# Will this change to a Trainium2 kernel pass its check?

The kernel runs 3 model parts in a row (gemma, jetmoe, whisper) on the 8 cores of one Trainium2 chip. It is written with Tile and Bass and kept as a source tree under src/, which a build step joins into one file. The check builds it, runs it in the instruction-level simulator with the race detector on, and compares the outputs with a reference. The source before the change passes.

## The change

~~~diff
--- a/src/common/arena.py
+++ b/src/common/arena.py
@@ -36,12 +36,12 @@
     def _tag(self, name):
         self.made += 1
         return f"{name}_{self.made}"
-    def tile(self, name, shape, dtype, part=0, parts=1):
+    def tile(self, name, shape, dtype, part=0, parts=1, at=0):
         offset, size = self.at[name]
         step = size // parts // 32 * 32
-        assert size_of(shape, dtype) <= step, (name, shape, step)
+        assert at % 32 == 0 and at + size_of(shape, dtype) <= step, (name, shape, step)
         tag = self._tag(name)
-        return self.pool.tile(list(shape), dtype, name=tag, tag=tag, offset=offset + part * step)
+        return self.pool.tile(list(shape), dtype, name=tag, tag=tag, offset=offset + part * step + at)
     def raw(self, name, offset, shape, dtype):
         tag = self._tag(name)
         return self.pool.tile(list(shape), dtype, name=tag, tag=tag, offset=offset)
--- a/src/common/norms.py
+++ b/src/common/norms.py
@@ -14,12 +14,13 @@
 def layer_norm(nc, consts, stats, x, pieces, out, eps):
     rows = x.shape[0]
     for i, (lo, hi) in enumerate(pieces):
-        nc.vector.bn_stats(out=stats[:, 6 * i : 6 * i + 6], in_=x[:, lo:hi])
+        read = nc.vector.bn_stats(out=stats[:, 6 * i : 6 * i + 6], in_=x[:, lo:hi])
     mean, var, scale = (stats[:, k : k + 1] for k in (18, 19, 20))
     nc.vector.bn_aggr(out=stats[:, 18:20], in_=stats[:, : 6 * len(pieces)])
     nc.vector.tensor_scalar(scale, var, eps, None, op0=ALU.add)
     nc.gpsimd.tensor_tensor(out=scale, in0=scale, in1=consts.neghalf[:rows, :], op=ALU.pow)
     nc.vector.tensor_scalar(out, x, mean, scale, op0=ALU.subtract, op1=ALU.mult)
+    return read
 def pair_sum(nc, arena, consts, bank, part):
     total = arena.bank(bank, [128, 1], F32)
     nc.tensor.matmul(total[:], consts.pair[:], part, start=True, stop=True)
--- a/src/common/reduce.py
+++ b/src/common/reduce.py
@@ -5,11 +5,11 @@
     return min(SPLIT, width - h * SPLIT)
 def parts_of(width, h):
     return [(i, i * STEP, min(STEP, half_width(width, h) - i * STEP)) for i in range(3)]
-def buffers(layer, first, last):
-    return [(f"{layer}_send", 3 * SPLIT * 2, first, last), (f"{layer}_recv", 2 * BLOCKS * SPLIT * 2, first, last)]
+def buffers(layer, first, last, sends=3):
+    return [(f"{layer}_send", sends * SPLIT * 2, first, last), (f"{layer}_recv", 2 * BLOCKS * SPLIT * 2, first, last)]
 class RowSums:
-    def __init__(self, kit, layer, width):
-        self.kit, self.layer, self.width = kit, layer, width
+    def __init__(self, kit, layer, width, sends=3):
+        self.kit, self.layer, self.width, self.sends = kit, layer, width, sends
         self.recv = {}
         for j in range(BLOCKS):
             for h in range(2):
@@ -19,7 +19,7 @@
     def open(self, *others):
         self.kit.exchange.open([*self.recv.values(), *others], len(self.recv) + 2 * len(others))
     def send_tile(self, j, h):
-        return self.kit.arena.tile(f"{self.layer}_send", [P, half_width(self.width, h)], BF16, part=(2 * j + h) % 3, parts=3)
+        return self.kit.arena.tile(f"{self.layer}_send", [P, half_width(self.width, h)], BF16, part=(2 * j + h) % self.sends, parts=self.sends)
     def send(self, j, h, rows):
         self.kit.exchange.scatter(self.recv[j, h][:], rows[:], "R (S p) f -> S (R p) f")
     def fold(self, steps, banks, first=True, last=True):
--- a/src/common/stream.py
+++ b/src/common/stream.py
@@ -1,15 +1,15 @@
 from src.common.order import behind
 from src.common.types import BF16, P
-RING_BYTES = 104 * 1024
+RING_BYTES = 100 * 1024
 class Load:
     def __init__(self, name, source, chunks, cols, rows=P, parts=None, home=None):
         self.name, self.chunks, self.cols, self.home = name, chunks, cols, home
         self.parts = parts or [(lambda t: t[:rows], source)]
         self.bytes = chunks * cols * 2
-def blocked(name, w, first, chunks, cols=None, rows=P):
+def blocked(name, w, first, chunks, cols=None, rows=P, home=None):
     lo, hi = cols or (0, w.shape[-1])
     source = w[first * rows : (first + chunks) * rows, lo:hi].rearrange("(c p) n -> p c n", p=rows)
-    return Load(name, source, chunks, hi - lo, rows)
+    return Load(name, source, chunks, hi - lo, rows, home=home)
 def striped(name, w, first, chunks, cols=None, base=0, count=None, home=None):
     lo, hi = cols or (0, w.shape[-1])
     count = count or w.shape[0] // P
--- a/src/gemma/attention.py
+++ b/src/gemma/attention.py
@@ -6,7 +6,7 @@
 class Attention:
     def __init__(self, kit):
         self.kit = kit
-        self.sums = RowSums(kit, "g_o", D)
+        self.sums = RowSums(kit, "g_o", D, 4)
         self.evac = Evacuate(kit.nc, "av")
         self.s, self.p = {}, {}
     def run(self):
--- a/src/gemma/finish.py
+++ b/src/gemma/finish.py
@@ -5,13 +5,14 @@
 from src.gemma.config import D
 NEXT_D, NEXT_EPS = 2048, 1e-5
 LEAD = 2
-PIECES = [(i, h) for i in range(3) for h in range(2)]
+PIECES = [(0, 0, 640), (1, 0, 512), (0, 640, 1152), (1, 512, 1152)]
 def open_gather(kit):
-    every = {}
-    for k, (i, h) in enumerate(PIECES):
-        lead = LEAD if k == 0 else 0
-        every[i, h] = kit.arena.tile("x3_all", [P, 4, lead + STEP], BF16, part=k, parts=6)
-    kit.exchange.open(list(every.values()))
+    every, at = [], 0
+    for k, (_, lo, hi) in enumerate(PIECES):
+        n = hi - lo + (LEAD if k == 0 else 0)
+        every.append(kit.arena.tile("x3_all", [P, 4, n], BF16, at=at))
+        at += -(-n * 8 // 32) * 32
+    kit.exchange.open(every)
     kit.keep(x3_all=every)
 def finish(kit):
     nc, arena = kit.nc, kit.arena
@@ -30,14 +31,14 @@
     total = norms.pair_sum(nc, arena, kit.consts, 4, small[:, 5:6])
     norms.rstd(nc, kit.consts, small[:, 6:7], total[:], NEXT_D, NEXT_EPS)
     norms.split_float(nc, x3[:, 0:1], x3[:, 1:2], small[:, 6:7])
-    for k, (i, h) in enumerate(PIECES):
+    for k, (h, lo, hi) in enumerate(PIECES):
         lead = LEAD if k == 0 else 0
-        send = x3[64 * h : 64 * h + 64, LEAD + i * STEP - lead : LEAD + (i + 1) * STEP]
-        kit.exchange.gather(kit["x3_all"][i, h][:], send, "R (j p) f -> S (R p) j f", {"j": 4})
+        send = x3[64 * h : 64 * h + 64, LEAD + lo - lead : LEAD + hi]
+        kit.exchange.gather(kit["x3_all"][k][:], send, "R (j p) f -> S (R p) j f", {"j": 4})
     kit.keep(x3=rows)
 def store(kit):
     out = kit.outs[0].rearrange("(j p) d -> p j d", p=P)
-    for (i, h), piece in kit["x3_all"].items():
-        lo = h * SPLIT + i * STEP
-        kit.nc.sync.dma_start(out=out[:, :, lo : lo + STEP], in_=piece[:, :, -STEP:])
+    for (h, lo, hi), piece in zip(PIECES, kit["x3_all"]):
+        first = h * SPLIT + lo
+        kit.nc.sync.dma_start(out=out[:, :, first : first + hi - lo], in_=piece[:, :, lo - hi :])
 
--- a/src/gemma/front.py
+++ b/src/gemma/front.py
@@ -14,15 +14,20 @@
         for t, x in enumerate(kit["g_x"]):
             nc.tensor.transpose(flipped[:, t * P : (t + 1) * P], x[:].rearrange("t (p c) -> t c p", c=DC)[:, c, :], kit.consts.ident[:])
         self.evac.scaled(self.hT[:, c, :], flipped[:], kit["g_ga"][:, c : c + 1])
-    def stats(self, t):
+    def stats(self, step):
         kit, nc = self.kit, self.kit.nc
-        if t == 0:
+        if step == 0:
             kit.keep(g_stats=kit.arena.tile("g_stats", [P, 8], F32), g_diag=kit.arena.tile("g_diag", [P, 4, P], F32))
-        stats, junk = kit["g_stats"], kit.arena.tile("g_junk", [P, D], BF16)
-        total, scale = stats[:, t : t + 1], stats[:, 4 + t : 5 + t]
-        norms.sum_squares(nc, (nc.scalar, nc.vector)[t % 2], junk[:], kit["g_x"][t][:], total)
-        norms.rstd(nc, kit.consts, scale, total, D, EPS)
-        nc.vector.tensor_scalar(kit["g_diag"][:, t, :], kit.consts.ident[:], scale, None, op0=ALU.mult)
+        stats = kit["g_stats"]
+        for t in (2 * (step // 3), 2 * (step // 3) + 1):
+            total, scale = stats[:, t : t + 1], stats[:, 4 + t : 5 + t]
+            if step % 3 == 0:
+                junk = kit.arena.tile("g_junk", [P, D], BF16)
+                norms.sum_squares(nc, (nc.scalar, nc.vector)[t % 2], junk[:], kit["g_x"][t][:], total)
+            elif step % 3 == 1:
+                norms.rstd(nc, kit.consts, scale, total, D, EPS)
+            else:
+                nc.vector.tensor_scalar(kit["g_diag"][:, t, :], kit.consts.ident[:], scale, None, op0=ALU.mult)
     def tables(self):
         kit, nc, arena = self.kit, self.kit.nc, self.kit.arena
         scales = arena.bank(7, [P, 4, P])
--- a/src/gemma/mlp.py
+++ b/src/gemma/mlp.py
@@ -9,12 +9,15 @@
     hidT = arena.tile("g_hidT", [P, FC, 4, CORES, 16], BF16)
     for m0 in range(0, FC, 3):
         banks = [arena.bank(i, [P, CORES, 4, 16]) for i in (0, 1, 2, 3, 5, 6)]
-        order = [(g, i) for g in range(3) for i in range(6)] if m0 == 0 else [(g, i) for i in (0, 3, 1, 4, 2, 5) for g in range(3)]
+        by_piece = [(g, i) for g in range(3) for i in range(6)]
+        order = [(g, i) for i in (0, 3, 1, 4, 2, 5) for g in range(3)] if m0 == 3 else by_piece
         for g, i in order:
             name, m = ("gate", "up")[i // 3], m0 + i % 3
             w = [stream.take(f"g_{name}{g}{half}") for half in range(2)]
             pairs = [(w[k // 3][:, k % 3, m * P : (m + 1) * P], h[g][:, :, k, :]) for k in range(6)]
             last = group(nc, banks[i][:].rearrange("p r j x -> p r (j x)"), pairs, start=g == 0, stop=g == 2)
+            if m0 == 6 and i == 5:
+                stream.free(*[f"g_{n}{g}{half}" for n in ("gate", "up") for half in range(2)])
         if m0 == 0:
             stream.resume(last)
         for i in range(3):
@@ -22,7 +25,6 @@
             nc.scalar.activation(out=act[:], in_=banks[i][:], func=AF.Gelu_apprx_tanh)
             out = hidT[:, m0 + i].rearrange("p j r x -> p r j x")
             nc.vector.tensor_tensor(out, act[:], banks[3 + i][:], op=ALU.mult)
-    stream.free(*[f"g_{n}{g}{half}" for n in ("gate", "up") for g in range(3) for half in range(2)])
     kit.keep(g_hidT=hidT)
 def down(kit):
     nc, arena, stream, hidT = kit.nc, kit.arena, kit.stream, kit["g_hidT"]
@@ -46,5 +48,4 @@
     finish.open_gather(kit)
     kit.fill()
     kit.keep(g_d=sums.fold([(k // 2, k % 2) for k in range(4, 8)], (5, 6, 7), first=False))
-    stream.resume(sums.last)
 
--- a/src/gemma/plan.py
+++ b/src/gemma/plan.py
@@ -33,7 +33,7 @@
     ("g_ga2_bf", SPLIT * 2, "g_qkv", "g_fold"),
     ("g_gm2", SPLIT * 4, "g_up", "g_out"),
     ("g_gm2_bf", SPLIT * 2, "g_qkv", "g_up"),
-    *buffers("g_o", "g_attn", "g_fold"),
+    *buffers("g_o", "g_attn", "g_fold", 4),
     ("g_x2", SPLIT * 4, "g_post", "g_out"),
     ("g_y", SPLIT * 4, "g_post", "g_post"),
     ("g_h2", SPLIT * 2, "g_post", "g_post"),
--- a/src/gemma/qkv.py
+++ b/src/gemma/qkv.py
@@ -3,6 +3,7 @@
 from src.gemma.config import DC, E, T
 from src.gemma.front import Front
 AHEAD = 2
+STATS = (4, 6, 8, 10, 12, 14)
 def project(kit):
     nc, arena, stream = kit.nc, kit.arena, kit.stream
     kit.keep(g_ga=kit.vectors.ready("g_ga", 1.0))
@@ -18,9 +19,9 @@
             front.flip(c)
         if c >= AHEAD:
             products(c - AHEAD)
-        if 4 <= c < 8:
-            front.stats(c - 4)
-        if c == 14:
+        if c in STATS:
+            front.stats(STATS.index(c))
+        if c == 16:
             front.tables()
     stream.free("g_k0", "g_q0", "g_k1", "g_q1")
     kT, qT = (arena.tile(n, [P, 2, T], BF16) for n in ("g_kT", "g_qT"))
--- a/src/gemma/setup.py
+++ b/src/gemma/setup.py
@@ -6,7 +6,7 @@
     nc, x = kit.nc, kit.ins["gemma_x"]
     tiles = [kit.arena.tile(f"g_in{t}", [P, D], BF16) for t in range(4)]
     for t in range(4):
-        nc.sync.dma_start(out=tiles[t][:], in_=x[t * P : (t + 1) * P, :])
+        (nc.sync, nc.scalar)[t % 2].dma_start(out=tiles[t][:], in_=x[t * P : (t + 1) * P, :])
     kit.keep(g_x=tiles)
 def first_loads(kit):
     nc = kit.nc
--- a/src/jetmoe/combine.py
+++ b/src/jetmoe/combine.py
@@ -8,7 +8,7 @@
         self.sums = RowSums(kit, "j", D)
     def piece(self, j, h, banks):
         kit, nc = self.kit, self.kit.nc
-        back, y, extra = kit["j_back"], kit["j_y"], kit.stream.take("j_extra")
+        back, y, extra = kit["j_back"], kit["j_y"], kit.stream.take("j_extra0" if j == 0 else "j_extra1")
         hid, t = kit["j_hid_head" if j == 0 else "j_hid_tail"], slice(j * P, (j + 1) * P)
         own = t if j == 0 else slice((j - 1) * P, j * P)
         pairs = ((back[:, 0, t], y[:, 0]), (hid[:, 1, own], y[:, 1]), (hid[:SB, 0, own], kit.stream.take("j_sd")[:SB, 0]))
@@ -17,7 +17,7 @@
             cols = slice(h * SPLIT + lo, h * SPLIT + lo + width)
             ps = kit.arena.bank(banks[(3 * h + i) % len(banks)], [P, width])
             group(nc, ps[:], [(lhsT, rhs[:, cols]) for lhsT, rhs in pairs])
-            nc.vector.tensor_tensor(send[:, lo : lo + width], ps[:], extra[:, j, cols], op=ALU.add)
+            nc.vector.tensor_tensor(send[:, lo : lo + width], ps[:], extra[:, max(0, j - 1), cols], op=ALU.add)
             if i == 2:
                 self.sums.send(j, h, send)
             yield
@@ -25,11 +25,12 @@
         for h in range(2):
             for _ in self.piece(0, h, (0, 1, 2, 3)):
                 pass
+        self.kit.stream.free("j_extra0")
     def tail(self):
         for j in range(1, BLOCKS):
             for h in range(2):
                 yield from self.piece(j, h, (4, 5))
-        self.kit.stream.free("j_sd", "j_extra")
+        self.kit.stream.free("j_sd", "j_extra1")
     def fold(self, blocks, banks):
         return self.sums.fold([(j, h) for j in blocks for h in range(2)], banks)
 
--- a/src/jetmoe/experts.py
+++ b/src/jetmoe/experts.py
@@ -56,6 +56,8 @@
                 if pending:
                     turn(kit, *pending, evac)
                 pending = (yT, ds)
+        if half == 1:
+            stream.hold()
         stream.free(*[f"j_down{k}" for k in range(first // 2, last // 2)])
     turn(kit, *pending, evac)
 def turn(kit, yT, ds, evac):
--- a/src/jetmoe/gather.py
+++ b/src/jetmoe/gather.py
@@ -1,5 +1,5 @@
 from src.common.matmul import Evacuate, group
-from src.common.reduce import SPLIT, STEP
+from src.common.reduce import SPLIT
 from src.common.types import ALU, BF16, F32, P
 from src.jetmoe.config import D, DC, SLOTS
 class Rows:
@@ -13,16 +13,16 @@
         self.hTe = self.kit.arena.tile("j_hTe", [P, DC, SLOTS], BF16)
         self.evac = Evacuate(self.kit.nc, "va")
         self.kit.keep(j_hTe=self.hTe)
-    def normalize(self, i, half):
-        nc, piece = self.kit.nc, self.kit["x3_all"][i, half]
-        if (i, half) == (0, 0):
+    def normalize(self, k, half, lo, hi):
+        nc, piece = self.kit.nc, self.kit["x3_all"][k]
+        if k == 0:
             nc.vector.tensor_tensor(self.scale[:], piece[:, :, 0], piece[:, :, 1], op=ALU.add)
-        lo = half * SPLIT + i * STEP
-        n = min(STEP, D - lo)
-        first = piece.shape[2] - STEP
+        first, lead = half * SPLIT + lo, piece.shape[2] - (hi - lo)
+        n = min(hi - lo, D - first)
         for j in range(4):
-            nc.vector.tensor_scalar(self.h[:, j, lo : lo + n], piece[:, j, first : first + n], self.scale[:, j : j + 1], None, op0=ALU.mult)
-        return range(lo // P, (lo + n) // P)
+            out, rows = self.h[:, j, first : first + n], piece[:, j, lead : lead + n]
+            nc.vector.tensor_scalar(out, rows, self.scale[:, j : j + 1], None, op0=ALU.mult)
+        return range(first // P, (first + n) // P)
     def gather(self, c):
         kit, nc = self.kit, self.kit.nc
         ps = kit.arena.bank(c % 4, [P, SLOTS])
--- a/src/jetmoe/overflow.py
+++ b/src/jetmoe/overflow.py
@@ -27,8 +27,8 @@
     nc = kit.nc
     count = nc.values_load(kit["j_total"][0:1, 0:1], min_val=0, max_val=T)
     with kit.tc.If(count > SLOTS, preferred_fallthrough_block=False):
-        for piece in pieces:
-            rows.normalize(*piece)
+        for k, piece in enumerate(pieces):
+            rows.normalize(k, *piece)
         for i in range(PASSES):
             one_pass(kit, SLOTS + i * MORE)
 def one_pass(kit, first):
--- a/src/jetmoe/plan.py
+++ b/src/jetmoe/plan.py
@@ -27,22 +27,27 @@
     ("j_hid", FC * SLOTS * 2, "j_up", "j_down"),
     ("j_yT", 2 * 3 * SLOTS * 2, "j_down", "j_down"),
     ("j_y", 2 * D * 2, "j_up", "w_self"),
-    *buffers("j", "j_sum", "w_self"),
+    *buffers("j", "j_down", "w_self"),
     *OVERFLOW,
+    *[(f"j_{n}2{i}", 4 * 512 * 2, "g_out", "j_up") for n in ("gate", "up") for i in range(2)],
     ("x4", SPLIT * 2, "j_out", "w_cross"),
 ]
 COLUMN_GROUPS = ((0, 9), (9, 18), (18, 22))
+HOME = ((2, 0), (2, 1))
 DOWN = ((0, 12), (12, 22))
 def loads(ins, extra):
     gate, up, down, sd = (ins[f"jetmoe_w_{n}"] for n in ("gate", "up", "down", "sd"))
     shared = lambda part: [blocked(f"j_{w}{i}{part}", ins[f"jetmoe_w_{w}"], 8 * i, 8) for i in range(2) for w in ("sg", "su")]
-    out = shared("head")
+    out, ahead = shared("head"), []
     for g, (lo, hi) in enumerate(COLUMN_GROUPS):
         for i in range(4):
-            out += [blocked(f"j_{n}{g}{i}", w[0], 4 * i, 4, (lo * 128, hi * 128)) for n, w in (("gate", gate), ("up", up))]
+            for n, w in (("gate", gate), ("up", up)):
+                at_home = (g, i) in HOME
+                load = blocked(f"j_{n}{g}{i}", w[0], 4 * i, 4, (lo * 128, hi * 128), home=f"j_{n}{g}{i}" if at_home else None)
+                (ahead if at_home else out).append(load)
+    out[4:4] = ahead
     out += [blocked(f"j_down{i}", down[0], 2 * i, 2) for i in range(FC // 2)]
     out.append(Load("j_sd", sd[:SB, :].rearrange("(c p) n -> p c n", c=1), 1, D, rows=SB))
-    out.append(Load("j_extra", extra[:, :, :], 4, D))
-    out += shared("tail")
-    return out
+    out.append(Load("j_extra0", extra[:, :1, :], 1, D))
+    return out + shared("tail"), Load("j_extra1", extra[:, 1:, :], 3, D)
 
--- a/src/jetmoe/shared.py
+++ b/src/jetmoe/shared.py
@@ -10,8 +10,9 @@
         kit, nc = self.kit, self.kit.nc
         flipped = kit.arena.bank(4 + c % 2, [P, T], BF16)
         for j in range(4):
-            nc.tensor.transpose(flipped[:, j * P : (j + 1) * P], self.h[:, j, c * P : (c + 1) * P], kit.consts.ident[:])
+            last = nc.tensor.transpose(flipped[:, j * P : (j + 1) * P], self.h[:, j, c * P : (c + 1) * P], kit.consts.ident[:])
         self.evac.scaled(self.hT[:, c, :], flipped[:], kit["j_gm"][:, c : c + 1])
+        return last
     def hidden(self, part, lo, hi, banks):
         kit, nc, arena, stream = self.kit, self.kit.nc, self.kit.arena, self.kit.stream
         n = hi - lo
--- a/src/schedule.py
+++ b/src/schedule.py
@@ -21,14 +21,15 @@
 STAGES = ["setup", *plan.STAGES, *moe_plan.STAGES, *whisper_plan.STAGES, "end"]
 HANDOVER = [
     ("x3", (2 + 1152) * 2, "g_out", "j_out"),
-    ("x3_all", 6 * 3104, "g_down", "j_shared"),
+    ("x3_all", 18464, "g_down", "j_shared"),
     ("x4_all", 4 * 2048 * 2, "w_cross", "w_cross"),
 ]
 def all_buffers():
     return consts.BUFFERS + plan.BUFFERS + moe_plan.BUFFERS + whisper_plan.BUFFERS + HANDOVER
 def all_loads(ins, extra):
     whisper = whisper_plan.loads(ins)
-    return plan.loads(ins, whisper[:2]) + moe_plan.loads(ins, extra) + whisper[2:]
+    moe, late = moe_plan.loads(ins, extra)
+    return plan.loads(ins, whisper[:2]) + moe + whisper[2:5] + [late] + whisper[5:]
 def run(tc, ctx, ins, outs):
     nc = tc.nc
     arena = Arena(tc, ctx, STAGES, all_buffers(), RING_BYTES)
@@ -73,17 +74,19 @@
     overflow.overflow(kit, rows, finish.PIECES)
     rows.start()
     side = Shared(kit, rows.h)
-    for i, half in finish.PIECES:
-        for c in rows.normalize(i, half):
+    for k, piece in enumerate(finish.PIECES):
+        for c in rows.normalize(k, *piece):
             rows.gather(c)
-            side.turn(c)
+            last = side.turn(c)
+    kit.stream.resume(last)
     finish.store(kit)
     for _ in side.hidden("head", 0, P, (6, 7)):
         pass
     experts.up(kit)
-    experts.down(kit)
     combine = Combine(kit)
     combine.sums.open(*whisper_setup.self_buffers(kit))
+    whisper_setup.bias_rows(kit)
+    experts.down(kit)
     combine.head()
     kit.filler = side.hidden("tail", P, 4 * P, (0, 1))
     kit.fill(2)
@@ -91,7 +94,6 @@
     kit.fill(2)
     kit.fill()
     kit.nc.scalar.preload_act_table(AF.Exp)
-    whisper_setup.bias_rows(kit)
     kit.filler = combine.tail()
     return combine
 def whisper(kit, combine):
--- a/src/whisper/plan.py
+++ b/src/whisper/plan.py
@@ -8,7 +8,7 @@
     *[(f"w_{n}_bf", DC * 2, "g_qkv", "g_down") for n in (*COLUMNS, *RAGGED, "b_up")],
     *[(f"w_{n}", DC * 4, "g_down", "w_mlp") for n in (*COLUMNS, *RAGGED[1:], "b_up")],
     ("w_b_ck", 12, "g_attn", "g_out"),
-    *[(f"w_{n}", D * 2, "j_out", "w_mlp") for n in ROWS],
+    *[(f"w_{n}", D * 2, "j_down", "w_mlp") for n in ROWS],
     ("w_mask", N * 4, "g_down", "w_self"),
     ("w_wck", DC * HC * 2, "g_front", "g_out"),
     ("w_wcv", DC * HC * 2, "g_front", "g_out"),
@@ -16,7 +16,7 @@
     ("w_memT", DC * FRAMES, "g_attn", "g_out"),
     ("w_cK", HEADS * FRAMES * 2, "g_qkv", "w_cross"),
     ("w_cV", 6 * HEADS * 65 * 2, "g_qkv", "w_cross"),
-    ("w_x", D * 2, "j_sum", "w_self"),
+    ("w_x", D * 2, "j_down", "w_self"),
     ("w_stats", 3 * 6 * 4 + 32, "w_self", "w_mlp"),
     ("w_hn", D * 2, "w_self", "w_mlp"),
     ("w_hT", DC * N * 2, "w_self", "w_mlp"),
@@ -28,9 +28,9 @@
     ("w_pT", HEADS * N * 2, "w_self", "w_self"),
     ("w_small", 4 * HEADS * 4, "w_self", "w_self"),
     ("w_mixT", 3 * N * 2, "w_self", "w_self"),
-    ("w_mixT_all", 8 * 3 * N * 2, "j_sum", "w_self"),
+    ("w_mixT_all", 8 * 3 * N * 2, "j_down", "w_self"),
     ("w_y", 2 * 160 * 2, "w_self", "w_co"),
-    ("w_y_all", D * 2, "j_sum", "w_self"),
+    ("w_y_all", D * 2, "j_down", "w_self"),
     ("w_xa", D * 4, "w_self", "w_self"),
     ("w_x5", D * 4, "w_self", "w_cross"),
     ("w_xc", D * 4, "w_cross", "w_co"),
--- a/src/whisper/rows.py
+++ b/src/whisper/rows.py
@@ -5,7 +5,8 @@
 def normed_turned(kit, x, gain, bias, fill=0):
     nc, arena = kit.nc, kit.arena
     hn = arena.tile("w_hn", [N, D], BF16)
-    norms.layer_norm(nc, kit.consts, arena.tile("w_stats", [N, 26], F32), x, PIECES, hn[:], EPS)
+    read = norms.layer_norm(nc, kit.consts, arena.tile("w_stats", [N, 26], F32), x, PIECES, hn[:], EPS)
+    kit.keep(w_stats_read=read)
     kit.fill(fill)
     return turned(kit, "w_hT", hn[:], kit[bias], kit[gain])
 def turned(kit, name, rows, bias, gain=None):
--- a/src/whisper/self_attn.py
+++ b/src/whisper/self_attn.py
@@ -6,6 +6,7 @@
     nc, arena, stream = kit.nc, kit.arena, kit.stream
     x = kit["w_x"][:N, :]
     hT = rows.normed_turned(kit, x, "w_g_a", "w_b_a", fill=4)
+    kit.stream.resume(kit["w_stats_read"])
     kit.keep(w_xa=rows.plus_bias(kit, "w_xa", x, "w_b_o"))
     qT = rows.heads(kit, "w_qT", stream.take("w_q"), hT, kit["w_b_q"], 1)
     kT = rows.heads(kit, "w_kT", stream.take("w_k"), hT, kit["w_b_k"], 2)
~~~

## Review

The change touches the weight stream, the arena offsets, the gather pieces and several lifetimes. The stream is the natural start: how do hold, free, resume and home behave in src/common/stream.py, and which order do they impose on the loads?

~~~text
$ cat -n src/common/stream.py | sed -n '1,80p'
1	from src.common.order import behind
2	from src.common.types import BF16, P
3	RING_BYTES = 104 * 1024
4	class Load:
5	    def __init__(self, name, source, chunks, cols, rows=P, parts=None, home=None):
6	        self.name, self.chunks, self.cols, self.home = name, chunks, cols, home
7	        self.parts = parts or [(lambda t: t[:rows], source)]
8	        self.bytes = chunks * cols * 2
9	def blocked(name, w, first, chunks, cols=None, rows=P):
10	    lo, hi = cols or (0, w.shape[-1])
11	    source = w[first * rows : (first + chunks) * rows, lo:hi].rearrange("(c p) n -> p c n", p=rows)
12	    return Load(name, source, chunks, hi - lo, rows)
13	def striped(name, w, first, chunks, cols=None, base=0, count=None, home=None):
14	    lo, hi = cols or (0, w.shape[-1])
15	    count = count or w.shape[0] // P
16	    source = w[base : base + P * count, lo:hi].rearrange("(p c) n -> p c n", p=P)[:, first : first + chunks, :]
17	    return Load(name, source, chunks, hi - lo, home=home)
18	class Stream:
19	    def __init__(self, tc, arena, loads):
20	        self.tc, self.nc, self.arena, self.loads = tc, tc.nc, arena, loads
21	        self.place, self.needs = [], []
22	        at = 0
23	        for i, w in enumerate(loads):
24	            if at + w.bytes > RING_BYTES:
25	                at = 0
26	            size = 0 if w.home else -(-w.bytes // 32) * 32
27	            self.place.append((at, at + size))
28	            at += size
29	            self.needs.append(self._before(i))
30	        assert len({w.name for w in loads}) == len(loads)
31	        self.done, self.tiles, self.next = set(), {}, 0
32	        self.held, self.gate = False, None
33	    def _before(self, i):
34	        lo, hi = self.place[i]
35	        return [j for j in range(i) if max(lo, self.place[j][0]) < min(hi, self.place[j][1])]
36	    def fill(self):
37	        while not self.held and self.next < len(self.loads) and all(self.loads[j].name in self.done for j in self.needs[self.next]):
38	            w = self.loads[self.next]
39	            shape, at = [P, w.chunks, w.cols], self.arena.ring_at + self.place[self.next][0]
40	            t = self.arena.tile(w.home, shape, BF16) if w.home else self.arena.raw(w.name, at, shape, BF16)
41	            for where, source in w.parts:
42	                load = self.nc.sync.dma_start(out=where(t), in_=source)
43	                if self.gate is not None:
44	                    behind(self.tc, load, self.gate, "weights wait for an exchange")
45	            self.tiles[w.name] = t
46	            self.next += 1
47	    def hold(self):
48	        self.held = True
49	    def resume(self, gate):
50	        self.held, self.gate = False, gate
51	        self.fill()
52	    def take(self, name):
53	        assert name in self.tiles, f"stream: {name} is not loaded yet"
54	        return self.tiles[name]
55	    def free(self, *names):
56	        self.done.update(names)
57	        self.fill()
~~~

How does src/common/arena.py place buffers by stage?

~~~text
$ cat -n src/common/arena.py | sed -n '1,70p'
1	import random
2	from concourse import bass
3	from src.common.types import BF16, F32, P, size_of
4	SBUF_BYTES = 207 * 1024
5	BANK_BYTES = 2048
6	BANKS = 8
7	def place_in_order(buffers, start):
8	    placed, at, top = [], {}, start
9	    for name, size, first, last in buffers:
10	        size = -(-size // 32) * 32
11	        offset = start
12	        for lo, hi in sorted((o, o + s) for o, s, f, l in placed if f <= last and first <= l):
13	            if offset + size <= lo:
14	                break
15	            offset = max(offset, hi)
16	        placed.append((offset, size, first, last))
17	        at[name], top = (offset, size), max(top, offset + size)
18	    return at, top
19	def lay_out(buffers, start, limit):
20	    assert len({b[0] for b in buffers}) == len(buffers) and all(b[2] <= b[3] for b in buffers)
21	    chance = random.Random(1)
22	    for spread in range(400):
23	        order = sorted(buffers, key=lambda b: -b[1] * (1 + chance.random() * spread / 100))
24	        at, top = place_in_order(order, start)
25	        if top <= limit:
26	            return at
27	    raise AssertionError(f"arena: the buffers do not fit ({top} > {limit})")
28	class Arena:
29	    def __init__(self, tc, ctx, stages, buffers, ring_bytes):
30	        index = {s: i for i, s in enumerate(stages)}
31	        self.ring_at = 0
32	        self.at = lay_out([(n, b, index[f], index[l]) for n, b, f, l in buffers], ring_bytes, SBUF_BYTES)
33	        self.pool = ctx.enter_context(tc.tile_pool(name="arena", bufs=1))
34	        self.psum = ctx.enter_context(tc.tile_pool(name="banks", bufs=1, space=bass.MemoryType.PSUM))
35	        self.made = 0
36	    def _tag(self, name):
37	        self.made += 1
38	        return f"{name}_{self.made}"
39	    def tile(self, name, shape, dtype, part=0, parts=1):
40	        offset, size = self.at[name]
41	        step = size // parts // 32 * 32
42	        assert size_of(shape, dtype) <= step, (name, shape, step)
43	        tag = self._tag(name)
44	        return self.pool.tile(list(shape), dtype, name=tag, tag=tag, offset=offset + part * step)
45	    def raw(self, name, offset, shape, dtype):
46	        tag = self._tag(name)
47	        return self.pool.tile(list(shape), dtype, name=tag, tag=tag, offset=offset)
48	    def bank(self, i, shape=(P, 512), dtype=F32, banks=1):
49	        assert size_of(shape, dtype) <= banks * BANK_BYTES and i + banks <= BANKS
50	        tag = self._tag(f"bank{i}")
51	        return self.psum.tile(list(shape), dtype, name=tag, tag=tag, offset=i * BANK_BYTES)
~~~

Stream loads are issued in list order, unless held, once the names they need are freed, and a gate can hold them behind an instruction; placement lets buffers share bytes solely when their stage ranges are disjoint. Hazards named: stage lifetimes, the x3_all offsets, a cycle of waits. What stages, buffers and loads does src/jetmoe/plan.py declare, and in which order do the loads stand before the change?

~~~text
$ cat -n src/jetmoe/plan.py | sed -n '1,60p'
1	from src.common.reduce import SPLIT, buffers
2	from src.common.stream import Load, blocked
3	from src.jetmoe.config import D, DC, FC, SB, SLOTS, T
4	from src.jetmoe.overflow import BUFFERS as OVERFLOW
5	STAGES = ["j_over", "j_gather", "j_shared", "j_up", "j_down", "j_sum", "j_out"]
6	BUFFERS = [
7	    ("j_gates", 16, "g_up", "j_over"),
8	    ("j_place", 16, "g_up", "j_over"),
9	    ("j_total", 32, "g_up", "j_over"),
10	    ("j_gates_bf", 8, "setup", "g_up"),
11	    ("j_route", 32 * 4, "g_up", "g_up"),
12	    ("j_count", 64, "g_up", "g_up"),
13	    ("j_tri", 512, "g_up", "g_up"),
14	    ("j_iota", SLOTS * 4, "g_up", "g_up"),
15	    ("j_pick", 4 * SLOTS * 2, "g_up", "j_gather"),
16	    ("j_weigh", 4 * SLOTS * 2, "g_up", "g_up"),
17	    ("j_back", 2 * T * 2, "g_up", "w_self"),
18	    ("j_gm", DC * 4, "g_up", "j_shared"),
19	    ("j_gm_bf", DC * 2, "setup", "g_up"),
20	    ("j_scale", 16, "j_over", "j_gather"),
21	    ("j_h", 4 * D * 2, "j_over", "j_shared"),
22	    ("j_hTe", DC * SLOTS * 2, "j_gather", "j_up"),
23	    ("j_hT", DC * T * 2, "j_gather", "j_out"),
24	    ("j_act", 4 * 1024, "j_shared", "j_out"),
25	    ("j_hid_head", 2 * 128 * 2, "j_shared", "j_sum"),
26	    ("j_hid_tail", 2 * 384 * 2, "j_sum", "w_self"),
27	    ("j_hid", FC * SLOTS * 2, "j_up", "j_down"),
28	    ("j_yT", 2 * 3 * SLOTS * 2, "j_down", "j_down"),
29	    ("j_y", 2 * D * 2, "j_up", "w_self"),
30	    *buffers("j", "j_sum", "w_self"),
31	    *OVERFLOW,
32	    ("x4", SPLIT * 2, "j_out", "w_cross"),
33	]
34	COLUMN_GROUPS = ((0, 9), (9, 18), (18, 22))
35	DOWN = ((0, 12), (12, 22))
36	def loads(ins, extra):
37	    gate, up, down, sd = (ins[f"jetmoe_w_{n}"] for n in ("gate", "up", "down", "sd"))
38	    shared = lambda part: [blocked(f"j_{w}{i}{part}", ins[f"jetmoe_w_{w}"], 8 * i, 8) for i in range(2) for w in ("sg", "su")]
39	    out = shared("head")
40	    for g, (lo, hi) in enumerate(COLUMN_GROUPS):
41	        for i in range(4):
42	            out += [blocked(f"j_{n}{g}{i}", w[0], 4 * i, 4, (lo * 128, hi * 128)) for n, w in (("gate", gate), ("up", up))]
43	    out += [blocked(f"j_down{i}", down[0], 2 * i, 2) for i in range(FC // 2)]
44	    out.append(Load("j_sd", sd[:SB, :].rearrange("(c p) n -> p c n", c=1), 1, D, rows=SB))
45	    out.append(Load("j_extra", extra[:, :, :], 4, D))
46	    out += shared("tail")
47	    return out
~~~

The change removes the resume on sums.last in src/gemma/mlp.py. The change's homes start in g_out. How are hold, free and the opens ordered in mlp.py, and what could fill issue before g_out?

~~~text
$ cat -n src/gemma/mlp.py | sed -n '1,52p'
1	from src.common.matmul import Evacuate, group
2	from src.common.reduce import SPLIT, RowSums, parts_of
3	from src.common.types import AF, ALU, BF16, CORES, P
4	from src.gemma import finish
5	from src.gemma.config import D, FC, T
6	def up(kit):
7	    nc, arena, stream = kit.nc, kit.arena, kit.stream
8	    h = kit["g_h2T"]
9	    hidT = arena.tile("g_hidT", [P, FC, 4, CORES, 16], BF16)
10	    for m0 in range(0, FC, 3):
11	        banks = [arena.bank(i, [P, CORES, 4, 16]) for i in (0, 1, 2, 3, 5, 6)]
12	        order = [(g, i) for g in range(3) for i in range(6)] if m0 == 0 else [(g, i) for i in (0, 3, 1, 4, 2, 5) for g in range(3)]
13	        for g, i in order:
14	            name, m = ("gate", "up")[i // 3], m0 + i % 3
15	            w = [stream.take(f"g_{name}{g}{half}") for half in range(2)]
16	            pairs = [(w[k // 3][:, k % 3, m * P : (m + 1) * P], h[g][:, :, k, :]) for k in range(6)]
17	            last = group(nc, banks[i][:].rearrange("p r j x -> p r (j x)"), pairs, start=g == 0, stop=g == 2)
18	        if m0 == 0:
19	            stream.resume(last)
20	        for i in range(3):
21	            act = arena.tile("g_gelu", [P, CORES, 4, 16], BF16, part=i, parts=3)
22	            nc.scalar.activation(out=act[:], in_=banks[i][:], func=AF.Gelu_apprx_tanh)
23	            out = hidT[:, m0 + i].rearrange("p j r x -> p r j x")
24	            nc.vector.tensor_tensor(out, act[:], banks[3 + i][:], op=ALU.mult)
25	    stream.free(*[f"g_{n}{g}{half}" for n in ("gate", "up") for g in range(3) for half in range(2)])
26	    kit.keep(g_hidT=hidT)
27	def down(kit):
28	    nc, arena, stream, hidT = kit.nc, kit.arena, kit.stream, kit["g_hidT"]
29	    sums = RowSums(kit, "g_d", D)
30	    evac = Evacuate(nc, "av")
31	    w = [stream.take(f"g_down{i}") for i in range(3)]
32	    sums.open()
33	    for j, h in [(j, h) for j in range(4) for h in range(2)]:
34	        send = sums.send_tile(j, h)
35	        for i, lo, width in parts_of(D, h):
36	            ps = arena.bank((3 * h + i) % 4, [P, width])
37	            lhsT = [hidT[:, k, j].rearrange("p r x -> p (r x)") for k in range(FC)]
38	            at = slice(h * SPLIT + lo, h * SPLIT + lo + width)
39	            group(nc, ps[:], [(lhsT[k], w[k // 3][:, k % 3, at]) for k in range(FC)])
40	            evac.copy(send[:, lo : lo + width], ps[:])
41	        sums.send(j, h, send)
42	        if (j, h) == (3, 0):
43	            sums.fold([(k // 2, k % 2) for k in range(4)], (5, 6, 7), last=False)
44	    stream.hold()
45	    stream.free(*[f"g_down{i}" for i in range(3)])
46	    finish.open_gather(kit)
47	    kit.fill()
48	    kit.keep(g_d=sums.fold([(k // 2, k % 2) for k in range(4, 8)], (5, 6, 7), first=False))
49	    stream.resume(sums.last)
~~~

The ring places depend on the sizes of all loads. What loads, stages and sizes does src/gemma/plan.py declare, so that ring positions under 100 KiB can be computed?

~~~text
$ cat -n src/gemma/plan.py | sed -n '1,80p'
1	from src.common.reduce import SPLIT, STEP, buffers
2	from src.common.stream import blocked, striped
3	from src.gemma.config import D, DC, FC, T
4	STAGES = ["g_front", "g_qkv", "g_attn", "g_fold", "g_post", "g_up", "g_down", "g_out"]
5	BUFFERS = [
6	    *[(f"g_in{t}", D * 2, "setup", "g_front") for t in range(4)],
7	    ("g_junk", D * 2, "g_front", "g_front"),
8	    ("g_stats", 64, "g_front", "g_qkv"),
9	    ("g_scale_row", T * 4, "g_front", "g_front"),
10	    ("g_diag", 4 * 128 * 4, "g_front", "g_front"),
11	    ("g_hT", DC * T * 2, "g_front", "g_qkv"),
12	    ("g_cos", T * 2, "setup", "g_front"),
13	    ("g_sin", T * 2, "setup", "g_front"),
14	    ("g_cosT", T * 4, "g_front", "g_qkv"),
15	    ("g_sinT", T * 4, "g_front", "g_qkv"),
16	    ("g_rope", 4 * T * 4, "g_qkv", "g_qkv"),
17	    ("g_qT", 2 * T * 2, "g_qkv", "g_attn"),
18	    ("g_kT", 2 * T * 2, "g_qkv", "g_attn"),
19	    ("g_v", 4 * 256 * 2, "g_qkv", "g_attn"),
20	    ("g_near", 128 * 4, "setup", "g_attn"),
21	    ("g_far", 128 * 4, "setup", "g_attn"),
22	    ("g_tanh", 2 * 384 * 4, "g_attn", "g_attn"),
23	    ("g_p", 2 * 384 * 2, "g_attn", "g_attn"),
24	    ("g_pT", 2 * 384 * 2, "g_attn", "g_attn"),
25	    ("g_small", 4 * 32, "g_attn", "g_attn"),
26	    ("g_mixT", 4 * 2 * 128 * 2, "g_attn", "g_attn"),
27	    ("g_own", SPLIT * 2, "setup", "g_post"),
28	    ("g_ga", DC * 4, "g_front", "g_front"),
29	    ("g_ga_bf", DC * 2, "setup", "g_front"),
30	    ("g_gm", DC * 4, "g_fold", "g_post"),
31	    ("g_gm_bf", DC * 2, "g_qkv", "g_fold"),
32	    ("g_ga2", SPLIT * 4, "g_fold", "g_post"),
33	    ("g_ga2_bf", SPLIT * 2, "g_qkv", "g_fold"),
34	    ("g_gm2", SPLIT * 4, "g_up", "g_out"),
35	    ("g_gm2_bf", SPLIT * 2, "g_qkv", "g_up"),
36	    *buffers("g_o", "g_attn", "g_fold"),
37	    ("g_x2", SPLIT * 4, "g_post", "g_out"),
38	    ("g_y", SPLIT * 4, "g_post", "g_post"),
39	    ("g_h2", SPLIT * 2, "g_post", "g_post"),
40	    ("g_post", 96, "g_post", "g_post"),
41	    ("g_hsend", DC * 64 * 2, "g_post", "g_up"),
42	    ("g_h2T", DC * T * 2, "g_fold", "g_up"),
43	    ("g_gelu", 3 * T * 2, "g_up", "g_up"),
44	    ("g_hidT", FC * T * 2, "g_up", "g_down"),
45	    *buffers("g_d", "g_down", "g_down"),
46	    ("g_y2", SPLIT * 4, "g_out", "g_out"),
47	    ("g_end", 96, "g_out", "g_out"),
48	    ("g_endjunk", STEP * 2, "g_out", "g_out"),
49	]
50	def loads(ins, memory):
51	    w = {n: ins[f"gemma_w_{n}"] for n in ("q", "k", "v", "o", "gate", "up", "down")}
52	    out = [striped(f"g_{n}{i}", w[n], 9 * i, 9) for i in range(2) for n in ("k", "q")]
53	    out += [striped(f"g_v{i}", w["v"], 9 * i, 9) for i in range(2)]
54	    out += [blocked(f"g_o{i}", w["o"], 0, 2, (SPLIT * i, SPLIT * i + SPLIT)) for i in range(2)]
55	    out += memory
56	    for g in range(3):
57	        for h in range(2):
58	            out += [striped(f"g_{n}{g}{h}", w[n], 3 * g, 3, base=h * SPLIT, count=9) for n in ("gate", "up")]
59	    out += [blocked(f"g_down{i}", w["down"], 3 * i, 3) for i in range(3)]
60	    return out
~~~

The late load j_extra1 goes after five whisper loads. What loads does src/whisper/plan.py list, in what order and of what size, and which stages are declared there?

~~~text
$ cat -n src/whisper/plan.py | sed -n '1,80p'
1	from src.common.stream import Load, blocked, striped
2	from src.whisper.config import D, DC, FC, FRAMES, HC, HEADS, N
3	STAGES = ["w_self", "w_cross", "w_co", "w_mlp"]
4	COLUMNS = ("g_a", "b_a", "g_c", "b_c", "g_m", "b_m", "b_cv")
5	RAGGED = ("b_ck", "b_q", "b_k", "b_v", "b_cq")
6	ROWS = ("b_o", "b_co", "b_down")
7	BUFFERS = [
8	    *[(f"w_{n}_bf", DC * 2, "g_qkv", "g_down") for n in (*COLUMNS, *RAGGED, "b_up")],
9	    *[(f"w_{n}", DC * 4, "g_down", "w_mlp") for n in (*COLUMNS, *RAGGED[1:], "b_up")],
10	    ("w_b_ck", 12, "g_attn", "g_out"),
11	    *[(f"w_{n}", D * 2, "j_out", "w_mlp") for n in ROWS],
12	    ("w_mask", N * 4, "g_down", "w_self"),
13	    ("w_wck", DC * HC * 2, "g_front", "g_out"),
14	    ("w_wcv", DC * HC * 2, "g_front", "g_out"),
15	    ("w_frames", 3 * D * 2, "g_qkv", "g_post"),
16	    ("w_memT", DC * FRAMES, "g_attn", "g_out"),
17	    ("w_cK", HEADS * FRAMES * 2, "g_qkv", "w_cross"),
18	    ("w_cV", 6 * HEADS * 65 * 2, "g_qkv", "w_cross"),
19	    ("w_x", D * 2, "j_sum", "w_self"),
20	    ("w_stats", 3 * 6 * 4 + 32, "w_self", "w_mlp"),
21	    ("w_hn", D * 2, "w_self", "w_mlp"),
22	    ("w_hT", DC * N * 2, "w_self", "w_mlp"),
23	    ("w_qT", 3 * N * 2, "w_self", "w_self"),
24	    ("w_kT", 3 * N * 2, "w_self", "w_self"),
25	    ("w_v", HC * 2, "w_self", "w_self"),
26	    ("w_s", 2 * HEADS * N * 4, "w_self", "w_self"),
27	    ("w_p", HEADS * N * 2, "w_self", "w_self"),
28	    ("w_pT", HEADS * N * 2, "w_self", "w_self"),
29	    ("w_small", 4 * HEADS * 4, "w_self", "w_self"),
30	    ("w_mixT", 3 * N * 2, "w_self", "w_self"),
31	    ("w_mixT_all", 8 * 3 * N * 2, "j_sum", "w_self"),
32	    ("w_y", 2 * 160 * 2, "w_self", "w_co"),
33	    ("w_y_all", D * 2, "j_sum", "w_self"),
34	    ("w_xa", D * 4, "w_self", "w_self"),
35	    ("w_x5", D * 4, "w_self", "w_cross"),
36	    ("w_xc", D * 4, "w_cross", "w_co"),
37	    ("w_cq", HEADS * N * 2, "w_cross", "w_cross"),
38	    ("w_cpT", 2 * 6 * N * 2, "w_cross", "w_cross"),
39	    ("w_om", 340 * 2, "w_cross", "w_cross"),
40	    ("w_om_all", 8 * 340 * 2, "w_cross", "w_co"),
41	    ("w_merge", 6 * 8 * HEADS * 4, "w_co", "w_co"),
42	    ("w_part", 8 * HC * 4, "w_co", "w_co"),
43	    ("w_mix", D * 2, "w_co", "w_co"),
44	    ("w_mixT2", DC * N * 2, "w_co", "w_co"),
45	    ("w_y2_all", D * 2, "w_cross", "w_co"),
46	    ("w_x6", D * 4, "w_co", "w_mlp"),
47	    ("w_xm", D * 4, "w_mlp", "w_mlp"),
48	    ("w_hidT", FC * N * 2, "w_mlp", "w_mlp"),
49	    ("w_ysend", D * 2, "w_mlp", "w_mlp"),
50	    ("w_yrecv", D * 2, "w_cross", "w_mlp"),
51	    ("w_ysum", D * 2, "w_mlp", "w_mlp"),
52	    ("w_y3_all", D * 2, "w_cross", "w_mlp"),
53	    ("w_end", D * 2, "w_mlp", "w_mlp"),
54	]
55	def loads(ins):
56	    w = {n: ins[f"whisper_w_{n}"] for n in ("q", "k", "v", "o", "cq", "ck", "cv", "co", "up", "down")}
57	    out = [striped(f"w_{n}", w[n], 0, DC, home=f"w_w{n}") for n in ("ck", "cv")]
58	    out += [striped(f"w_{n}", w[n], 0, DC) for n in ("q", "k", "v")]
59	    groups = w["o"].rearrange("(g r) n -> g r n", g=4)
60	    parts = [(lambda t, g=g: t[:, 3 * g : 3 * g + 2], groups[g, :256, :].rearrange("(m p) n -> p m n", p=128)) for g in range(4)]
61	    parts += [(lambda t, g=g: t[:64, 3 * g + 2], groups[g, 256:, :]) for g in range(4)]
62	    out.append(Load("w_o", None, 12, 160, parts=parts))
63	    out += [striped(f"w_{n}", w[n], 0, DC) for n in ("cq", "co")]
64	    out += [striped(f"w_up{i}", w["up"], 5 * i, 5) for i in range(2)]
65	    out += [blocked(f"w_down{i}", w["down"], 3 * i, (3, 2)[i]) for i in range(2)]
66	    return out
~~~

A hold is added after the last down group in src/jetmoe/experts.py. Which loads does the experts code take and free?

~~~text
$ cat -n src/jetmoe/experts.py | sed -n '1,75p'
1	from src.common.matmul import Evacuate
2	from src.common.types import AF, ALU, BF16, P
3	from src.jetmoe.config import D, DC, FC, REST, SB, SLOTS
4	from src.jetmoe.plan import COLUMN_GROUPS, DOWN
5	UNIT = 3
6	class Banks:
7	    def __init__(self, kit, count):
8	        self.kit, self.count, self.used = kit, count, 0
9	    def next(self):
10	        self.used += 1
11	        return self.kit.arena.bank((self.used - 1) % self.count, [P, UNIT, SLOTS])
12	def unit_product(kit, acc, weights, moving, first, last):
13	    weight, blocks, end = weights
14	    for m in range(blocks):
15	        for k in range(first, last):
16	            start = k == 0 and m == 0
17	            kit.nc.tensor.matmul(acc[:, m, :], weight(m, k), moving(k), start=start, stop=k == end, skip_group_check=True)
18	def up(kit):
19	    nc, arena, stream, hTe = kit.nc, kit.arena, kit.stream, kit["j_hTe"]
20	    hid = arena.tile("j_hid", [P, FC, SLOTS], BF16)
21	    y = arena.tile("j_y", [P, 2, D], BF16)
22	    nc.gpsimd.dma_start(out=y[REST:, 1, :], in_=kit.ins["jetmoe_w_sd"][SB:, :])
23	    kit.keep(j_hid=hid, j_y=y)
24	    banks, n = Banks(kit, 8), 0
25	    for g, (lo, hi) in enumerate(COLUMN_GROUPS):
26	        units = [range(f, min(f + UNIT, hi)) for f in range(lo, hi, UNIT)]
27	        acc = [[banks.next() for _ in range(2)] for _ in units]
28	        for half in range(2):
29	            names = [[f"j_{w}{g}{2 * half + i}" for i in range(2)] for w in ("gate", "up")]
30	            w = [[stream.take(name) for name in pair] for pair in names]
31	            for u, fs in enumerate(units):
32	                for i in range(2):
33	                    block = lambda m, k: w[i][k % 8 // 4][:, k % 4, (fs[0] - lo + m) * P : (fs[0] - lo + m + 1) * P]
34	                    unit_product(kit, acc[u][i], (block, len(fs), DC - 1), lambda k: hTe[:, k, :], 8 * half, 8 * half + 8)
35	                if half == 1:
36	                    act = arena.tile("j_act", [P, UNIT, SLOTS], BF16, part=n % 4, parts=4)
37	                    nc.scalar.activation(out=act[:, : len(fs), :], in_=acc[u][0][:, : len(fs), :], func=AF.Silu)
38	                    nc.vector.tensor_tensor(hid[:, fs[0] : fs[-1] + 1, :], act[:, : len(fs), :], acc[u][1][:, : len(fs), :], op=ALU.mult)
39	                    n += 1
40	            stream.free(*names[0], *names[1])
41	def down(kit):
42	    nc, arena, stream, hid = kit.nc, kit.arena, kit.stream, kit["j_hid"]
43	    units = [range(d, min(d + UNIT, DC)) for d in range(0, DC, UNIT)]
44	    banks = Banks(kit, 6)
45	    acc = [banks.next() for _ in units]
46	    evac = Evacuate(nc, "va")
47	    pending = None
48	    for half, (first, last) in enumerate(DOWN):
49	        w = {k: stream.take(f"j_down{k // 2}") for k in range(first, last)}
50	        for u, ds in enumerate(units):
51	            block = lambda m, k: w[k][:, k % 2, (ds[0] + m) * P : (ds[0] + m + 1) * P]
52	            unit_product(kit, acc[u], (block, len(ds), FC - 1), lambda k: hid[:, k, :], first, last)
53	            if half == 1:
54	                yT = arena.tile("j_yT", [P, UNIT, SLOTS], BF16, part=u % 2, parts=2)
55	                evac.copy(yT[:, : len(ds), :], acc[u][:, : len(ds), :])
56	                if pending:
57	                    turn(kit, *pending, evac)
58	                pending = (yT, ds)
59	        stream.free(*[f"j_down{k}" for k in range(first // 2, last // 2)])
60	    turn(kit, *pending, evac)
61	def turn(kit, yT, ds, evac):
62	    nc, y, n = kit.nc, kit["j_y"], len(ds) * P
63	    for k, rows in ((0, P), (1, REST)):
64	        flipped = kit.arena.bank(6 + k, [P, n], BF16)
65	        for m in range(len(ds)):
66	            nc.tensor.transpose(flipped[:rows, m * P : (m + 1) * P], yT[:, m, k * P : k * P + rows], kit.consts.ident[:])
67	        evac.copy(y[:rows, k, ds[0] * P : ds[0] * P + n], flipped[:rows])
~~~

With the hold at src/jetmoe/experts.py line 60 of the change, j_extra1 must be loaded before it, since combine.tail takes it before the resume. Lines 22 to 28 of stream.py give the ring rule. What are the exact dimension constants?

~~~text
$ grep -rnE '^[A-Z][A-Z_0-9, ]* = ' src
src/jetmoe/experts.py:5:UNIT = 3
src/jetmoe/config.py:1:T, D, HIDDEN, SHARED = 512, 2048, 2816, 1408
src/jetmoe/config.py:2:DC = D // 128
src/jetmoe/config.py:3:FC = HIDDEN // 128
src/jetmoe/config.py:4:SLOTS = 160
src/jetmoe/config.py:5:REST = SLOTS - 128
src/jetmoe/config.py:6:SU = SHARED // 8
src/jetmoe/config.py:7:SB = SU - (128 - REST)
src/jetmoe/config.py:8:ALL = ("core_a", "core_b", "hbm")
src/jetmoe/config.py:9:SHARDS = {
src/jetmoe/overflow.py:5:PASSES = 4
src/jetmoe/overflow.py:6:MORE = (T - SLOTS) // PASSES
src/jetmoe/overflow.py:7:BUFFERS = [
src/jetmoe/plan.py:5:STAGES = ["j_over", "j_gather", "j_shared", "j_up", "j_down", "j_sum", "j_out"]
src/jetmoe/plan.py:6:BUFFERS = [
src/jetmoe/plan.py:34:COLUMN_GROUPS = ((0, 9), (9, 18), (18, 22))
src/jetmoe/plan.py:35:DOWN = ((0, 12), (12, 22))
src/jetmoe/finish.py:4:NEXT_D = 1280
src/whisper/cross_attn.py:5:MAX_AT, LOW_AT, ROW = HC + HEADS, HC + 2 * HEADS, HC + 3 * HEADS
src/whisper/config.py:1:N, D, HEADS, E, FRAMES = 96, 1280, 5, 64, 768
src/whisper/config.py:2:DC = D // 128
src/whisper/config.py:3:HC = HEADS * E
src/whisper/config.py:4:FC = 5120 // 8 // 128
src/whisper/config.py:5:EPS, SCALE = 1e-5, 0.125
src/whisper/config.py:6:PIECES = ((0, 512), (512, 1024), (1024, 1280))
src/whisper/config.py:7:ALL = ("core_a", "core_b", "hbm")
src/whisper/config.py:8:PAIR = ("core_a", "core_b")
src/whisper/config.py:9:SHARDS = {
src/whisper/plan.py:3:STAGES = ["w_self", "w_cross", "w_co", "w_mlp"]
src/whisper/plan.py:4:COLUMNS = ("g_a", "b_a", "g_c", "b_c", "g_m", "b_m", "b_cv")
src/whisper/plan.py:5:RAGGED = ("b_ck", "b_q", "b_k", "b_v", "b_cq")
src/whisper/plan.py:6:ROWS = ("b_o", "b_co", "b_down")
src/whisper/plan.py:7:BUFFERS = [
src/whisper/memory.py:4:HALF = FRAMES // 2
src/schedule.py:21:STAGES = ["setup", *plan.STAGES, *moe_plan.STAGES, *whisper_plan.STAGES, "end"]
src/schedule.py:22:HANDOVER = [
src/gemma/config.py:1:T, D, E, HIDDEN = 512, 2304, 256, 9216
src/gemma/config.py:2:DC = D // 128
src/gemma/config.py:3:FC = HIDDEN // 8 // 128
src/gemma/config.py:4:EPS = 1e-6
(72 lines in all)
~~~

Ring of 102400 bytes: g_up21 now lands at 13824 to 20736, over g_v0 at 18432 to 23040. Where does src/gemma/qkv.py free g_v0 and g_v1?

~~~text
$ cat -n src/gemma/qkv.py | sed -n '1,65p'
1	from src.common.matmul import group
2	from src.common.types import ALU, BF16, F32, P
3	from src.gemma.config import DC, E, T
4	from src.gemma.front import Front
5	AHEAD = 2
6	def project(kit):
7	    nc, arena, stream = kit.nc, kit.arena, kit.stream
8	    kit.keep(g_ga=kit.vectors.ready("g_ga", 1.0))
9	    front = Front(kit)
10	    kq = [arena.bank(2 + i) for i in range(4)]
11	    def products(c):
12	        for i, ps in enumerate(kq):
13	            w = stream.take(f"g_{'kkqq'[i]}{c // 9}")
14	            half = i % 2 * P
15	            nc.tensor.matmul(ps[:], w[:, c % 9, half : half + P], front.hT[:, c, :], start=c == 0, stop=c == DC - 1)
16	    for c in range(DC + AHEAD):
17	        if c < DC:
18	            front.flip(c)
19	        if c >= AHEAD:
20	            products(c - AHEAD)
21	        if 4 <= c < 8:
22	            front.stats(c - 4)
23	        if c == 14:
24	            front.tables()
25	    stream.free("g_k0", "g_q0", "g_k1", "g_q1")
26	    kT, qT = (arena.tile(n, [P, 2, T], BF16) for n in ("g_kT", "g_qT"))
27	    turn(kit, kT, kq[0], kq[1], 0)
28	    turn(kit, qT, kq[2], kq[3], 1)
29	    kit.keep(g_kT=kT, g_qT=qT)
30	    values(kit, front.hT)
31	def turn(kit, out, lo, hi, part):
32	    nc, cos, sin = kit.nc, kit["g_cosT"], kit["g_sinT"]
33	    cos, sin = (a[:].rearrange("p t e -> p (t e)") for a in (cos, sin))
34	    a, b = (kit.arena.tile("g_rope", [P, T], F32, part=2 * part + i, parts=4) for i in range(2))
35	    nc.vector.tensor_tensor(a[:], lo[:], cos, op=ALU.mult)
36	    nc.vector.tensor_tensor(b[:], hi[:], sin, op=ALU.mult)
37	    nc.vector.tensor_tensor(out[:, 0, :], a[:], b[:], op=ALU.subtract)
38	    a, b = (kit.arena.tile("g_rope", [P, T], F32, part=2 * part + i, parts=4) for i in range(2))
39	    nc.vector.tensor_tensor(a[:], hi[:], cos, op=ALU.mult)
40	    nc.vector.tensor_tensor(b[:], lo[:], sin, op=ALU.mult)
41	    nc.vector.tensor_tensor(out[:, 1, :], a[:], b[:], op=ALU.add)
42	def values(kit, hT):
43	    nc, arena, stream = kit.nc, kit.arena, kit.stream
44	    v = arena.tile("g_v", [P, 4, E], BF16)
45	    w = [stream.take(f"g_v{i}") for i in range(2)]
46	    for t in range(4):
47	        ps = arena.bank((7, 0)[t % 2], [P, E])
48	        group(nc, ps[:], [(hT[:, c, t * P : (t + 1) * P], w[c // 9][:, c % 9, :]) for c in range(DC)])
49	        nc.scalar.mul(out=v[:, t, :], in_=ps[:], mul=kit["g_stats"][:, 4 + t : 5 + t])
50	    stream.free("g_v0", "g_v1")
51	    kit.keep(g_v=v)
~~~

By stream.py lines 22 to 37 the home loads have empty ranges and no needs, so fill in g_up can reach them after four shared heads at 62208 to 73472, once gate10 and up10 are freed. What does a pool do when offset tiles overlap live ones?

~~~text
$ grep -rnE 'offset=|overlap|[Dd]eadlock|released|release' docs
(library or docs, not printed)
~~~

The sum of buffers live in g_down also holds constants. What buffers does src/common/consts.py declare, so that the room of 211968 minus 102400 bytes can be compared with the buffers live in g_down plus four homes?

~~~text
$ grep -rnE . src/common/consts.py
1:from src.common.types import ALU, BF16, CORES, F32, P
2:BUFFERS = [
3:    ("ident", P * 2, "setup", "end"),
4:    ("ones", P * 4, "setup", "g_qkv"),
5:    ("fold", 8 * P * 2, "setup", "end"),
6:    ("lane", 16 * 2, "setup", "end"),
7:    ("pair", P * 4, "setup", "end"),
8:    ("neghalf", 32, "setup", "end"),
9:]
10:def mark(nc, t, width, base, step=-1, rows=1):
11:    nc.gpsimd.affine_select(out=t, in_=t, compare_op=ALU.not_equal, fill=1.0, base=base, pattern=[[step, width]], channel_multiplier=rows)
12:class Consts:
13:    def __init__(self, nc, arena):
14:        self.nc, self.arena = nc, arena
15:        self.ident = arena.tile("ident", [P, P], BF16)
16:        nc.gpsimd.memset(self.ident[:], 0.0)
17:        mark(nc, self.ident[:], P, 0)
18:    def finish(self):
19:        nc, arena = self.nc, self.arena
20:        self.ones = arena.tile("ones", [P, P], F32)
21:        nc.gpsimd.memset(self.ones[:], 1.0)
22:        self.neghalf = arena.tile("neghalf", [P, 1], F32)
23:        nc.gpsimd.memset(self.neghalf[:], -0.5)
24:        self.lane = arena.tile("lane", [P, 16], BF16)
25:        nc.gpsimd.memset(self.lane[:], 0.0)
26:        for r in range(CORES):
27:            mark(nc, self.lane[:], 16, -16 * r)
28:        self.fold = arena.tile("fold", [P, 8, P], BF16)
29:        nc.gpsimd.memset(self.fold[:], 0.0)
30:        for k in range(8):
31:            nc.gpsimd.tensor_copy(self.fold[:, k, 16 * k : 16 * k + 16], self.lane[:])
32:        self.pair = arena.tile("pair", [P, P], F32)
33:        nc.gpsimd.memset(self.pair[:], 0.0)
34:        for base in (0, 64, -64):
35:            mark(nc, self.pair[:], P, base)
~~~

The grep pointed to docs/trainium-docs/programming-models/02-tile.md lines 29 to 50 on offset tiles that may overlap, with a first write that waits for earlier tiles. What happens to a tile that is still used after an overlapping later tile is written?

~~~text
$ cat -n docs/trainium-docs/programming-models/02-tile.md | sed -n '46,62p'
(library or docs, not printed)
~~~

By the page, Tile holds back the first write of a tile placed with an offset until the last use of each tile that was written before it on those bytes. Which buffer the overlap in g_down falls on is not worked out here, since the placement order of arena.py decides it. Does the check show the cycle?

## Verdict

1. mlp.up now frees gate/up per piece in its last pass; four Loads get homes with stages g_out to j_up and stand after the four shared heads.
2. Before, jetmoe loads lay in the ring, guarded by needs. A home has size 0 (stream.py 26), so needs is empty. No hold stands between mlp.py line 19 and line 44. Ring: g_down0 to g_down2 end at 62208, the heads (8*176*2 each, the shape likely) at 73472, over pieces 0 and 1 freed in mlp.up. The homes are thus written in g_up, before g_down.
3. Arena room: 211968-102400=109568. Buffers live in g_down sum to 102272, constants included; four homes add 16384: 118656. At least 9088 bytes overlap, on g_hidT (9216), g_d_send (6912), g_d_recv (18432) or the bf16 vectors (416). Nearly all in g_hidT is unlikely, so g_d_send or g_d_recv is likely hit.
4. Its first write then waits for the last home read, the matmuls of experts.up, which depend on g_d: a cycle.
5. Closed: the x3_all offsets sum to 5152+4096+4096+5120=18464; j_extra1 (63232 to 75520) overlaps j_down3 and j_down4, freed before the new hold; g_up21 needs g_q1 and g_v0, freed in qkv.py 25 and 50.
6. Open: the early collective, behind, norms and remote DMA counts were not read; weighed lower.

Forecast: deadlock.

## The check

~~~text
tile_stack_gemma_jetmoe_whisper.py: 39 modules, 1764 lines
E   concourse.bass_interp.DeadlockException: Deadlock detected!
E   Tile j_gate20_278_1520 (needed by I-1521, InstDMACopy from src/common/stream.py:42) is waiting for a slot of tag 'j_gate20_278' (without tag= or offset=, a tile's tag is its name) of pool 'arena' (bufs=1); live tiles on the bytes of that tag's free slots: g_hidT_246_1181.
E   Tile bank0_317_1670 (needed by I-1671, InstMatmult from src/common/matmul.py:5) is waiting for a slot of tag 'bank0_317' (without tag= or offset=, a tile's tag is its name) of pool 'banks' (bufs=1); live tiles on the bytes of that tag's free slots: bank0_312_1623.
E   If tiles on the same bytes must be live at the same time, give one of them other bytes, for example with offset= or a larger ring window.
Core 0 deadlocked waiting for tile slot j_gate20_278_1520 (space=SB, bytes=524288, tag=Some("j_gate20_278_arena_95")) in I-1521
Core 0 deadlocked waiting for tile slot bank0_317_1670 (space=PSUM, bytes=262144, tag=Some("bank0_317_banks_98")) in I-1671
(cores stuck: [0]; every core's waits and its program are in check.log)
1 failed
~~~

## Finding the cause

The answer deadlock held; the message names j_gate20 waiting on live g_hidT and bank0_317 waiting on bank0_312, so whether g_d_send or g_d_recv is hit is not shown yet. Which waits does check.log list beside these two?

~~~text
$ grep -rnE 'bank0_312|bank0_317|j_gate20|j_up20|I-1623|I-1624|I-1521|g_hidT_246' check.log
2:Core 0, ins I-1523, InstDMACopy from src/common/stream.py:42 deadlocked waiting for instruction I-1521, InstDMACopy from src/common/stream.py:42 to start in instruction I-1523
4592:Core 0, ins I-3956, InstMatmult from src/jetmoe/experts.py:17 deadlocked waiting for instruction I-1521, InstDMACopy from src/common/stream.py:42 to complete in instruction I-3956
4597:Core 0, ins I-3957, InstMatmult from src/jetmoe/experts.py:17 deadlocked waiting for instruction I-1521, InstDMACopy from src/common/stream.py:42 to complete in instruction I-3957
4599:Core 0, ins I-3958, InstMatmult from src/jetmoe/experts.py:17 deadlocked waiting for instruction I-1521, InstDMACopy from src/common/stream.py:42 to complete in instruction I-3958
4603:Core 0, ins I-3959, InstMatmult from src/jetmoe/experts.py:17 deadlocked waiting for instruction I-1521, InstDMACopy from src/common/stream.py:42 to complete in instruction I-3959
4617:Core 0, ins I-3964, InstMatmult from src/jetmoe/experts.py:17 deadlocked waiting for instruction I-1521, InstDMACopy from src/common/stream.py:42 to complete in instruction I-3964
4621:Core 0, ins I-3965, InstMatmult from src/jetmoe/experts.py:17 deadlocked waiting for instruction I-1521, InstDMACopy from src/common/stream.py:42 to complete in instruction I-3965
4624:Core 0, ins I-3966, InstMatmult from src/jetmoe/experts.py:17 deadlocked waiting for instruction I-1521, InstDMACopy from src/common/stream.py:42 to complete in instruction I-3966
4629:Core 0, ins I-3967, InstMatmult from src/jetmoe/experts.py:17 deadlocked waiting for instruction I-1521, InstDMACopy from src/common/stream.py:42 to complete in instruction I-3967
4648:Core 0, ins I-3972, InstMatmult from src/jetmoe/experts.py:17 deadlocked waiting for instruction I-1521, InstDMACopy from src/common/stream.py:42 to complete in instruction I-3972
4653:Core 0, ins I-3973, InstMatmult from src/jetmoe/experts.py:17 deadlocked waiting for instruction I-1521, InstDMACopy from src/common/stream.py:42 to complete in instruction I-3973
4657:Core 0, ins I-3974, InstMatmult from src/jetmoe/experts.py:17 deadlocked waiting for instruction I-1521, InstDMACopy from src/common/stream.py:42 to complete in instruction I-3974
4663:Core 0, ins I-3975, InstMatmult from src/jetmoe/experts.py:17 deadlocked waiting for instruction I-1521, InstDMACopy from src/common/stream.py:42 to complete in instruction I-3975
4782:Core 0, ins I-4004, InstMatmult from src/jetmoe/experts.py:17 deadlocked waiting for instruction I-1521, InstDMACopy from src/common/stream.py:42 to complete in instruction I-4004
4787:Core 0, ins I-4005, InstMatmult from src/jetmoe/experts.py:17 deadlocked waiting for instruction I-1521, InstDMACopy from src/common/stream.py:42 to complete in instruction I-4005
4789:Core 0, ins I-4006, InstMatmult from src/jetmoe/experts.py:17 deadlocked waiting for instruction I-1521, InstDMACopy from src/common/stream.py:42 to complete in instruction I-4006
[cut]
~~~

Does check.log name g_d_send, g_d_recv or another engine's wait at the point of the stop?

~~~text
$ grep -rnE 'waiting|blocked|g_d_(send|recv)|next instruction|stuck' check.log
2:Core 0, ins I-1523, InstDMACopy from src/common/stream.py:42 deadlocked waiting for instruction I-1521, InstDMACopy from src/common/stream.py:42 to start in instruction I-1523
3:Core 0, ins I-1525, InstDMACopy from src/common/stream.py:42 deadlocked waiting for instruction I-1523, InstDMACopy from src/common/stream.py:42 to start in instruction I-1525
4:Core 0, ins I-1527, InstDMACopy from src/common/stream.py:42 deadlocked waiting for instruction I-1525, InstDMACopy from src/common/stream.py:42 to start in instruction I-1527
5:Core 0, ins I-1529, InstDMACopy from src/common/stream.py:42 deadlocked waiting for instruction I-1527, InstDMACopy from src/common/stream.py:42 to start in instruction I-1529
6:Core 0, ins I-1531, InstDMACopy from src/common/stream.py:42 deadlocked waiting for instruction I-1529, InstDMACopy from src/common/stream.py:42 to start in instruction I-1531
7:Core 0, ins I-1569, InstDMACopy from src/common/stream.py:42 deadlocked waiting for instruction I-1531, InstDMACopy from src/common/stream.py:42 to start in instruction I-1569
8:Core 0, ins I-1571, InstDMACopy from src/common/stream.py:42 deadlocked waiting for instruction I-1569, InstDMACopy from src/common/stream.py:42 to start in instruction I-1571
9:Core 0, ins I-1573, InstDMACopy from src/common/stream.py:42 deadlocked waiting for instruction I-1571, InstDMACopy from src/common/stream.py:42 to start in instruction I-1573
10:Core 0, ins I-1633, InstTensorCopy from src/common/matmul.py:15 deadlocked waiting for instruction I-1523, InstDMACopy from src/common/stream.py:42 to start in instruction I-1633
11:Core 0, ins I-1644, InstTensorCopy from src/common/matmul.py:17 deadlocked waiting for instruction I-1523, InstDMACopy from src/common/stream.py:42 to start in instruction I-1644
12:Core 0, ins I-1655, InstTensorCopy from src/common/matmul.py:15 deadlocked waiting for instruction I-1633, InstTensorCopy from src/common/matmul.py:15 to start in instruction I-1655
13:Core 0, ins I-1656, InstRemoteDMABroadcastHostgenTriggerAnt from src/common/exchange.py:20 deadlocked waiting for instruction I-1644, InstTensorCopy from src/common/matmul.py:17 to complete in instruction I-1656
14:Core 0, ins I-1656, InstRemoteDMABroadcastHostgenTriggerAnt from src/common/exchange.py:20 deadlocked waiting for instruction I-1633, InstTensorCopy from src/common/matmul.py:15 to complete in instruction I-1656
15:Core 0, ins I-1656, InstRemoteDMABroadcastHostgenTriggerAnt from src/common/exchange.py:20 deadlocked waiting for instruction I-1655, InstTensorCopy from src/common/matmul.py:15 to complete in instruction I-1656
16:Core 0, ins I-1657, InstRemoteWaitInc from src/common/exchange.py:21 deadlocked waiting for instruction I-1656, InstRemoteDMABroadcastHostgenTriggerAnt from src/common/exchange.py:20 to complete in instruction I-1657
[cut]
~~~

The log shows the second half of the cycle: the copies I-1633 and I-1644 of src/common/matmul.py lines 15 and 17 wait for the home load I-1523 to start. Does the kernel build and pass once the home loads stand behind a ring load that the stream reaches after g_down?

The build stops because j_gate20 (I-1521) waits for live g_hidT, while I-1671 waits for bank0. In src/jetmoe/plan.py the change puts four home loads at out[4:4]. Their ring range is empty, so stream.py line 37 finds no needs, and the frees in mlp.up reach them in g_up, though their bytes are reserved from g_out. j_gate20 then waits for the last matmul on g_hidT, and the next home loads queue behind it (I-1523 waits for I-1521 to start). The copies I-1633 and I-1644 of matmul.py into the g_down send tiles wait for I-1523, likely because g_d_send shares their bytes. The banks stay full, so the matmuls on g_hidT cannot finish: a cycle.

~~~diff
--- a/src/jetmoe/plan.py
+++ b/src/jetmoe/plan.py
@@ -45,7 +45,7 @@
                 at_home = (g, i) in HOME
                 load = blocked(f"j_{n}{g}{i}", w[0], 4 * i, 4, (lo * 128, hi * 128), home=f"j_{n}{g}{i}" if at_home else None)
                 (ahead if at_home else out).append(load)
-    out[4:4] = ahead
+    out[12:12] = ahead
     out += [blocked(f"j_down{i}", down[0], 2 * i, 2) for i in range(FC // 2)]
     out.append(Load("j_sd", sd[:SB, :].rearrange("(c p) n -> p c n", c=1), 1, D, rows=SB))
     out.append(Load("j_extra0", extra[:, :1, :], 1, D))
~~~

The kernel should build and pass: j_up02 lies at 18432 to 27648, over g_down0 at 20736 to 34560, which is freed only under the hold of mlp.down, so the homes behind it are issued at the resume after side.turn, inside g_out to j_up. The early collective is the remaining risk.

~~~text
tile_stack_gemma_jetmoe_whisper.py: 39 modules, 1764 lines
Relative error of output 0 in the simulator: 6.087e-03
Relative error of output 1 in the simulator: 7.199e-03
Relative error of output 2 in the simulator: 8.683e-03
1 passed
~~~

## Why

In src/jetmoe/plan.py the change puts four home loads at out[4:4], with bytes reserved from g_out, and the frees in mlp.up let the stream issue them in g_up. At the build, j_gate20 (I-1521) waits for live g_hidT, and I-1523 waits for I-1521 to start. Copies I-1633 and I-1644 of matmul.py wait for I-1523 to start, and I-1671, a matmul of mlp.down on g_hidT, waits for bank0: a cycle. That g_d_send shares a later home's bytes is likely; the runs do not isolate it. Moving only the homes to out[12:12], after j_up02, whose ring range overlaps g_down0, passed. In every version here a home load has no needs of its own, so its place in the list, the needs of the loads ahead and the holds decide when stream.py issues it, not its buffer's first stage.

Read before the verdict: src/common/stream.py:1-80, src/common/arena.py:1-70, src/jetmoe/plan.py:1-60, src/gemma/mlp.py:1-52, src/gemma/plan.py:1-80, src/whisper/plan.py:1-80, src/jetmoe/experts.py:1-75, src/gemma/qkv.py:1-65, docs/trainium-docs/programming-models/02-tile.md:46-62.
